# Will this change to a Trainium2 kernel pass its check?

The kernel runs 3 model parts in a row (falcon3, mt5d, qwen306) on the 8 cores of one Trainium2 chip. It is written with Tile and Bass and kept as a source tree under src/, which a build step joins into one file. The check builds it, runs it in the instruction-level simulator with the race detector on, and compares the outputs with a reference. The source before the change passes.

## The change

~~~diff
--- a/src/common/softmax.py
+++ b/src/common/softmax.py
@@ -12,6 +12,14 @@
     if other is not None:
         k.V.wait(k.V.up(k.dve.tensor_tensor(total, total, other, ALU.add)))
     return k.V.up(k.dve.reciprocal(total, total))
+def spread(k, out, sums, rows):
+    for i, r in enumerate(sums):
+        mm = k.pe.matmul(out, r.to_broadcast([128, out.shape[0]]), k.c.ident_f[:, rows], start=i == 0, stop=i == len(sums) - 1, skip_group_check=True)
+    return mm
+def over(k, out, product, sums, inverses, full, total):
+    k.V.wait(total)
+    k.V.wait(k.V.up(k.dve.reciprocal(inverses, sums)), full)
+    return k.V.up(k.dve.tensor_tensor(out, product, inverses, ALU.mult))
 def divide(k, rows, inverses, after, line=None):
     line = line or k.V
     line.wait(after)
--- a/src/mt5d/attention.py
+++ b/src/mt5d/attention.py
@@ -3,14 +3,18 @@
 from src.common.kernel import X
 from src.mt5d import qkv
 from src.mt5d.config import GROUPS, SCALE
+def masked(k):
+    p = k.m
+    for g in range(3):
+        k.pe.matmul(k.bank[3 + g][:, 0:192], k.c.ident[:], p.mask[g][:], start=True, stop=True)
 def scores(k, g):
     p = k.m
     b = k.bank[3 + g]
     k.P.wait(p.qk_in)
     for head, token, n, row in GROUPS[g]:
         half = slice(64 * head, 64 * head + 64)
-        k.pe.matmul(b[row:row + n, 0:192], p.qk[half, 0, token:token + n], p.qk[half, 1, :], start=True, stop=True)
-    return k.P.up(k.pe.matmul(b[:, 0:192], k.c.ident[:], p.mask[g][:], start=False, stop=True, skip_group_check=True))
+        mm = k.pe.matmul(b[row:row + n, 0:192], p.qk[half, 0, token:token + n], p.qk[half, 1, :], start=False, stop=True, skip_group_check=True)
+    return k.P.up(mm)
 def exps(k, g, full):
     p = k.m
     rows = k.bank[3 + g][:, 0:192]
@@ -18,32 +22,43 @@
     k.V.wait(full)
     ready = softmax.shift(k, m, SCALE, k.V.up(k.dve.reduce_max(m, rows, X)))
     return softmax.exps(k, p.p[g][:], rows, m, SCALE, r, ready)
-def turned(k, g, rows):
-    p = k.m
-    b = k.bank[g].bitcast(BF16)
+def turned(k, p, pT, banks, rows):
+    n, tiles, marks = pT.shape[0], pT.shape[1], []
     k.P.wait(rows)
-    for u in range(2):
-        full = k.pe.transpose(b[0:96, 128 * u:128 * u + 128], p.p[g][:, 96 * u:96 * u + 96], k.c.ident[:])
-    line, copy = (k.A, k.act.copy) if g == 1 else (k.V, k.dve.tensor_copy)
-    line.wait(k.P.up(full))
-    return line.up(copy(p.pT[g][:], b[0:96, 0:256].rearrange("p (u n) -> p u n", u=2)))
+    for i, (bank, lo, line, copy) in enumerate(banks):
+        hi = banks[i + 1][1] if i + 1 < len(banks) else tiles
+        b = k.bank[bank].bitcast(BF16)
+        for t in range(lo, hi):
+            full = k.pe.transpose(b[0:n, 128 * (t - lo):128 * (t - lo) + 128], p[:, n * t:n * t + n], k.c.ident[:])
+        line.wait(k.P.up(full))
+        marks.append(line.up(copy(pT[:, lo:hi, :], b[0:n, 0:128 * (hi - lo)].rearrange("p (t n) -> p t n", n=128))))
+    return marks
+def spread(k, g, sums, bank):
+    for head, token, n, row in GROUPS[g]:
+        mm = softmax.spread(k, k.bank[bank][64 * head:64 * head + 64, token:token + n], sums, slice(row, row + n))
+    return k.P.up(mm)
+def weighed(k, g, v, pT, bank, turns):
+    k.P.wait(*turns)
+    for head, token, n, row in GROUPS[g]:
+        last = pT.shape[1] - 1
+        for t in range(last + 1):
+            mm = k.pe.matmul(k.bank[bank][64 * head:64 * head + 64, token:token + n], v[:, t, 64 * head:64 * head + 64],
+                             pT[:, t, row:row + n], start=t == 0, stop=t == last, skip_group_check=True)
+    return k.P.up(mm)
 def run(k):
     p = k.m
     qkv.run(k)
+    masked(k)
     full = [scores(k, g) for g in range(3)]
     done = [exps(k, g, full[g]) for g in range(3)]
     qkv.turn_v(k)
-    total = softmax.inverse(k, p.small[:, 3:6], done[2])
-    rows = [softmax.divide(k, p.p[g][:], p.small[:, 3 + g:4 + g], total, k.A if g == 1 else None) for g in range(3)]
-    turns = [turned(k, g, rows[g]) for g in range(3)]
-    b = k.bank[7]
+    turns = []
+    for g in range(3):
+        banks = [(g, 0, k.V, k.dve.tensor_copy)] + [(3 + g, 1, k.A, k.act.copy)] * (g == 2)
+        turns.append(turned(k, p.p[g], p.pT[g], banks, done[g]))
+        total = spread(k, g, [p.small[:, 3 + g:4 + g]], 3)
     k.P.wait(p.v_in)
     for g in range(3):
-        k.P.wait(turns[g])
-        for head, token, n, row in GROUPS[g]:
-            for u in range(2):
-                mm = k.pe.matmul(b[64 * head:64 * head + 64, token:token + n], p.v[:, u, 64 * head:64 * head + 64],
-                                 p.pT[g][:, u, row:row + n], start=u == 0, stop=u == 1, skip_group_check=True)
-    k.V.wait(k.P.up(mm))
-    p.mix_in = k.V.up(k.dve.tensor_copy(p.mix[:], b[:, 0:192]))
+        mm = weighed(k, g, p.v, p.pT[g], 7, turns[g])
+    p.mix_in = softmax.over(k, p.mix[:], k.bank[7][:, 0:192], k.bank[3][:, 0:192], p.inv[:], mm, total)
 
--- a/src/mt5d/cross.py
+++ b/src/mt5d/cross.py
@@ -1,7 +1,6 @@
 from src.common import softmax
-from src.common.arena import BF16
 from src.common.kernel import X
-from src.mt5d import memory, qkv
+from src.mt5d import attention, memory, qkv
 from src.mt5d.config import GROUPS, SCALE
 def scores(k, g):
     p = k.m
@@ -20,33 +19,24 @@
     ready = softmax.shift(k, m, SCALE, k.V.up(k.dve.reduce_max(m2, b[1], X)), m2)
     softmax.exps(k, p.cp[g][:, 0:512], b[0][:], m, SCALE, r, ready)
     return softmax.exps(k, p.cp[g][:, 512:640], b[1], m, SCALE, r2, ready)
-def turned(k, g, rows):
-    p = k.m
-    b = k.bank[g].bitcast(BF16)
-    k.P.wait(rows)
-    for t in range(5):
-        full = k.pe.transpose(b[:, 128 * t:128 * t + 128], p.cp[g][:, 128 * t:128 * t + 128], k.c.ident[:])
-    line, copy = (k.A, k.act.copy) if g == 1 else (k.V, k.dve.tensor_copy)
-    line.wait(k.P.up(full))
-    return line.up(copy(p.cpT[g][:], b[:, 0:640].rearrange("p (t n) -> p t n", t=5)))
 def run(k):
     p = k.m
     k.P.wait(*p.w_in["wcq"])
-    p.qk_in = qkv.factored(k, p.qk[:, 0:1, :], k.bank[6], 1, qkv.product(k, p.wcq, k.bank[6]))
+    q = qkv.product(k, p.wcq, k.bank[6])
+    memory.values(k, 7, 0, 4)
+    p.qk_in = qkv.factored(k, p.qk[:, 0:1, :], k.bank[6], 1, q)
+    memory.take_values(k, 7, 0, 4, k.V, k.dve.tensor_copy)
     full = [scores(k, g) for g in range(3)]
+    memory.values(k, 6, 4, 5)
+    memory.take_values(k, 6, 4, 5, k.A, k.act.copy)
     done = [exps(k, g, full[g]) for g in range(3)]
-    memory.values(k, (6, 7), k.V, k.dve.tensor_copy)
-    total = softmax.inverse(k, p.small[:, 6:9], done[2], p.small[:, 9:12])
-    rows = [softmax.divide(k, p.cp[g][:], p.small[:, 6 + g:7 + g], total, k.A if g == 1 else None) for g in range(3)]
-    turns = [turned(k, g, rows[g]) for g in range(3)]
-    b = k.bank[3]
-    k.P.wait(p.cv_in)
+    turns = []
     for g in range(3):
-        k.P.wait(turns[g])
-        for head, token, n, row in GROUPS[g]:
-            for t in range(5):
-                mm = k.pe.matmul(b[64 * head:64 * head + 64, token:token + n], p.cv[:, t, 64 * head:64 * head + 64],
-                                 p.cpT[g][:, t, row:row + n], start=t == 0, stop=t == 4, skip_group_check=True)
-    k.V.wait(k.P.up(mm))
-    p.mix_in = k.V.up(k.dve.tensor_copy(p.mix[:], b[:, 0:192]))
+        banks = [(g, 0, k.V, k.dve.tensor_copy)] + [(3 + g, 2, k.A, k.act.copy)] * (g == 2)
+        turns.append(attention.turned(k, p.cp[g], p.cpT[g], banks, done[g]))
+        total = attention.spread(k, g, [p.small[:, i + g:i + g + 1] for i in (6, 9)], 3)
+    k.P.wait(*p.cv_in)
+    for g in range(3):
+        mm = attention.weighed(k, g, p.cv, p.cpT[g], 7, turns[g])
+    p.mix_in = softmax.over(k, p.mix[:], k.bank[7][:, 0:192], k.bank[3][:, 0:192], p.inv[:], mm, total)
 
--- a/src/mt5d/memory.py
+++ b/src/mt5d/memory.py
@@ -19,15 +19,16 @@
             mm = k.pe.matmul(b[:, 0:hi - lo], p.wck[:, j, :], p.memT[:, j, lo:hi], start=j == 0, stop=j == 5)
         line.wait(k.P.up(mm))
         line.up(copy(p.ck[:, lo:hi], b[:, 0:hi - lo]))
-def values(k, banks, line, copy):
+def values(k, bank, lo, hi):
+    p, b = k.m, k.bank[bank]
+    k.P.wait(*p.memT_in, *p.w_in["wcv"], *p.cv_in)
+    for t in range(lo, hi):
+        for j in range(6):
+            mm = k.pe.matmul(b[:, 128 * (t - lo):128 * (t - lo) + 128], p.memT[:, j, 128 * t:128 * t + 128], p.wcv[:, j, :],
+                             start=t == lo and j == 0, stop=j == 5, skip_group_check=True)
+    p.cv_full = k.P.up(mm)
+def take_values(k, bank, lo, hi, line, copy):
     p = k.m
-    k.P.wait(*p.memT_in, *p.w_in["wcv"])
-    for bank, lo, hi in ((banks[0], 0, 4), (banks[1], 4, 5)):
-        b = k.bank[bank]
-        for t in range(lo, hi):
-            for j in range(6):
-                mm = k.pe.matmul(b[:, 128 * (t - lo):128 * (t - lo) + 128], p.memT[:, j, 128 * t:128 * t + 128], p.wcv[:, j, :],
-                                 start=t == lo and j == 0, stop=j == 5, skip_group_check=True)
-        line.wait(k.P.up(mm))
-        p.cv_in = line.up(copy(p.cv[:, lo:hi, :], b[:, 0:128 * (hi - lo)].rearrange("p (t n) -> p t n", n=128)))
+    line.wait(p.cv_full)
+    p.cv_in.append(line.up(copy(p.cv[:, lo:hi, :], k.bank[bank][:, 0:128 * (hi - lo)].rearrange("p (t n) -> p t n", n=128))))
 
--- a/src/mt5d/plan.py
+++ b/src/mt5d/plan.py
@@ -37,6 +37,8 @@
         self.small = S.take("m_small", [128, 16], F32, live)
         self.qk = S.take("m_qk", [128, 2, 192], BF16, live)
         self.mix = S.take("m_mix", [128, 192], BF16, live)
+        self.inv = S.take("m_inv", [128, 192], F32, live)
+        self.cv_in = []
         S = a.region("S", 13, 8)
         self.vT = S.take("m_vT", [128, 192], BF16, (M_QKV, M_SELF))
         self.v = S.take("m_v", [96, 2, 128], BF16, (M_QKV, M_SELF))
~~~

## Review

The first question is which files src/ holds and where the mt5d attention, cross, memory, plan and softmax code, and the kernel class they use, are placed.

~~~text
$ wc -l src/*
    1 src/NAME
  206 src/build.py
   42 src/common/arena.py
   95 src/common/consts.py
   38 src/common/exchange.py
   24 src/common/kernel.py
   74 src/common/lines.py
   43 src/common/norms.py
   15 src/common/products.py
   18 src/common/shards.py
   20 src/common/softmax.py
    4 src/common/stages.py
   35 src/common/stream.py
    3 src/common/tokens.py
    5 src/common/warm.py
   48 src/falcon3/attention.py
    6 src/falcon3/config.py
   43 src/falcon3/down.py
   71 src/falcon3/ffn.py
  120 src/falcon3/front.py
   49 src/falcon3/load.py
   58 src/falcon3/plan.py
   31 src/falcon3/reduce.py
   45 src/falcon3/wo.py
    6 src/main.py
   48 src/mt5d/attention.py
    7 src/mt5d/config.py
   51 src/mt5d/cross.py
   43 src/mt5d/ffn.py
   30 src/mt5d/load.py
   32 src/mt5d/memory.py
   27 src/mt5d/out.py
   48 src/mt5d/plan.py
   38 src/mt5d/qkv.py
   19 src/mt5d/reduce.py
   52 src/qwen306/attention.py
   17 src/qwen306/cache.py
    5 src/qwen306/config.py
   40 src/qwen306/ffn.py
   24 src/qwen306/load.py
   46 src/qwen306/plan.py
   62 src/qwen306/qkv.py
  201 src/schedule.py
 1890 total
~~~

The listing placed the mt5d files and src/common/lines.py, arena.py, kernel.py. How does lines.py turn wait and up into semaphore waits and increments?

~~~text
$ cat -n src/common/lines.py | sed -n '1,74p'
1	class Counter:
2	    def __init__(self, k, name):
3	        self.k, self.sem, self.n, self.base, self.clocks = k, k.tc.alloc_semaphore(name), 0, 0, {}
4	        k.counters.append(self)
5	    def up(self, ins, by=1, line=None):
6	        ins.then_inc(self.sem, by)
7	        self.n += by
8	        self.clocks[self.n] = dict(line.seen)
9	        return self, self.n
10	def implies(mark, other):
11	    (who, n), (c, m) = mark, other
12	    return n >= m if who is c else who.clocks[n].get(c, 0) >= m
13	class Line(Counter):
14	    def __init__(self, k, eng, name):
15	        super().__init__(k, name)
16	        self.eng, self.seen, self.name, self.open = eng, {}, name, set()
17	    def up(self, ins):
18	        mark = super().up(ins, 1, self)
19	        for touched in self.open:
20	            self.k.section.touch(mark, *touched)
21	        self.open = set()
22	        return mark
23	    def wait(self, *marks):
24	        for m in marks:
25	            if m is None:
26	                continue
27	            who, n = m
28	            if n > who.base and n > self.seen.get(who, 0):
29	                self.eng.wait_ge(who.sem, n - who.base)
30	                for c, v in (*who.clocks[n].items(), (who, n)):
31	                    self.seen[c] = max(v, self.seen.get(c, 0))
32	class Engine:
33	    def __init__(self, line):
34	        self.line = line
35	    def __getattr__(self, name):
36	        method, line = getattr(self.line.eng, name), self.line
37	        def call(*args, **kw):
38	            named = (("out" if i == 0 else "", a) for i, a in enumerate(args))
39	            for key, a in (*named, *kw.items()):
40	                if hasattr(a, "tensor"):
41	                    line.open.add((a.tensor.name, key in ("out", "accum_out")))
42	            return method(*args, **kw)
43	        return call
44	class Section:
45	    def __init__(self, k):
46	        self.k, self.done, self.last = k, {}, {}
47	    def __enter__(self):
48	        for c in self.k.counters:
49	            c.base = c.n
50	        self.body = self.k.tc.tile_critical(done=self.done)
51	        self.body.__enter__()
52	        self.k.section = self
53	        return self
54	    def touch(self, mark, name, writes):
55	        who, n = mark
56	        self.last.setdefault((name, writes), {})[who] = n
57	    def marks(self, name):
58	        found = dict(self.last.get((name, True), {}))
59	        if not (found and name in self.k.arena.constants):
60	            for who, n in self.last.get((name, False), {}).items():
61	                found[who] = max(n, found.get(who, 0))
62	        found = list(found.items())
63	        return [m for m in found if not any(implies(o, m) for o in found if o is not m)]
64	    def __exit__(self, *exc):
65	        if exc[0] is None:
66	            for c in self.k.counters:
67	                if c.n > c.base:
68	                    self.done[c.sem, c.n - c.base] = []
69	                assert not getattr(c, "open", None), f"{c.name}: no mark behind the uses of {c.open}"
70	            for name in dict.fromkeys(name for name, _ in self.last):
71	                for who, n in self.marks(name):
72	                    self.done.setdefault((who.sem, n - who.base), []).append(self.k.arena.tensors[name][:])
73	        self.k.section = None
74	        return self.body.__exit__(*exc)
~~~

The listing gives src/mt5d/cross.py 51 lines. Which banks, columns and rows do the cross scores and exps use before the change?

~~~text
$ cat -n src/mt5d/cross.py | sed -n '1,51p'
1	from src.common import softmax
2	from src.common.arena import BF16
3	from src.common.kernel import X
4	from src.mt5d import memory, qkv
5	from src.mt5d.config import GROUPS, SCALE
6	def scores(k, g):
7	    p = k.m
8	    k.P.wait(p.qk_in)
9	    for head, token, n, row in GROUPS[g]:
10	        half = slice(64 * head, 64 * head + 64)
11	        for bank, lo, hi in ((g, 0, 512), (3 + g, 512, 640)):
12	            mm = k.pe.matmul(k.bank[bank][row:row + n, 0:hi - lo], p.qk[half, 0, token:token + n], p.ck[half, lo:hi], start=True, stop=True)
13	    return k.P.up(mm)
14	def exps(k, g, full):
15	    p = k.m
16	    b = (k.bank[g], k.bank[3 + g][:, 0:128])
17	    m, m2, r, r2 = (p.small[:, 3 * i + g:3 * i + g + 1] for i in range(4))
18	    k.V.wait(full)
19	    k.dve.reduce_max(m, b[0][:], X)
20	    ready = softmax.shift(k, m, SCALE, k.V.up(k.dve.reduce_max(m2, b[1], X)), m2)
21	    softmax.exps(k, p.cp[g][:, 0:512], b[0][:], m, SCALE, r, ready)
22	    return softmax.exps(k, p.cp[g][:, 512:640], b[1], m, SCALE, r2, ready)
23	def turned(k, g, rows):
24	    p = k.m
25	    b = k.bank[g].bitcast(BF16)
26	    k.P.wait(rows)
27	    for t in range(5):
28	        full = k.pe.transpose(b[:, 128 * t:128 * t + 128], p.cp[g][:, 128 * t:128 * t + 128], k.c.ident[:])
29	    line, copy = (k.A, k.act.copy) if g == 1 else (k.V, k.dve.tensor_copy)
30	    line.wait(k.P.up(full))
31	    return line.up(copy(p.cpT[g][:], b[:, 0:640].rearrange("p (t n) -> p t n", t=5)))
32	def run(k):
33	    p = k.m
34	    k.P.wait(*p.w_in["wcq"])
35	    p.qk_in = qkv.factored(k, p.qk[:, 0:1, :], k.bank[6], 1, qkv.product(k, p.wcq, k.bank[6]))
36	    full = [scores(k, g) for g in range(3)]
37	    done = [exps(k, g, full[g]) for g in range(3)]
38	    memory.values(k, (6, 7), k.V, k.dve.tensor_copy)
39	    total = softmax.inverse(k, p.small[:, 6:9], done[2], p.small[:, 9:12])
40	    rows = [softmax.divide(k, p.cp[g][:], p.small[:, 6 + g:7 + g], total, k.A if g == 1 else None) for g in range(3)]
41	    turns = [turned(k, g, rows[g]) for g in range(3)]
42	    b = k.bank[3]
43	    k.P.wait(p.cv_in)
44	    for g in range(3):
45	        k.P.wait(turns[g])
46	        for head, token, n, row in GROUPS[g]:
47	            for t in range(5):
48	                mm = k.pe.matmul(b[64 * head:64 * head + 64, token:token + n], p.cv[:, t, 64 * head:64 * head + 64],
49	                                 p.cpT[g][:, t, row:row + n], start=t == 0, stop=t == 4, skip_group_check=True)
50	    k.V.wait(k.P.up(mm))
51	    p.mix_in = k.V.up(k.dve.tensor_copy(p.mix[:], b[:, 0:192]))
~~~

The listing gives src/mt5d/qkv.py 38 lines. Which banks do product, factored and turn_v use, and which waits do they hold?

~~~text
$ cat -n src/mt5d/qkv.py | sed -n '1,38p'
1	from src.common.arena import BF16
2	from src.common.kernel import ALU
3	def begin(k, y0):
4	    p = k.m
5	    p.norm.begin(k.f.y0T[:, 0:6, 0:24], "mt5d_g_a", y0, p.h)
6	def masks(k):
7	    p, c = k.m, k.c
8	    for g in range(3):
9	        mask = k.dve.tensor_scalar(p.mask[g][:], c.key_at[:], c.tok[:, g:g + 1], -1.0e30, ALU.is_gt, ALU.mult)
10	    k.V.up(mask)
11	def send(k):
12	    k.x.gather(k.m.h_all[:], k.m.h[:].rearrange("p i n -> p (i n)"), "R p f -> S p R f")
13	def send_factors(k):
14	    k.x.gather(k.m.r_all[:], k.m.r[:], "R p f -> S p R f")
15	def product(k, w, b, at=0):
16	    p = k.m
17	    for j in range(6):
18	        mm = k.pe.matmul(b[:, at:at + 192].rearrange("p (r n) -> p r n", r=8), w[:, j, :], p.h_all[:, :, 24 * j:24 * j + 24],
19	                         start=at == 0 and j == 0, stop=j == 5, skip_group_check=True)
20	    return k.P.up(mm)
21	def factored(k, out, b, n, full):
22	    k.V.wait(full)
23	    r = k.m.r_all[:].rearrange("p r n -> p (r n)").unsqueeze(1).to_broadcast([128, n, 192])
24	    return k.V.up(k.dve.tensor_tensor(out, b[:, 0:192 * n].rearrange("p (i n) -> p i n", i=n), r, ALU.mult))
25	def run(k):
26	    p = k.m
27	    k.P.wait(*p.w_in["wq"], *p.w_in["wk"], *p.w_in["wv"])
28	    product(k, p.wq, k.bank[0])
29	    p.qk_in = factored(k, p.qk[:], k.bank[0], 2, product(k, p.wk, k.bank[0], 192))
30	    p.vT_in = factored(k, p.vT[:].unsqueeze(1), k.bank[1], 1, product(k, p.wv, k.bank[1]))
31	def turn_v(k):
32	    p = k.m
33	    b = k.bank[6].bitcast(BF16)
34	    k.P.wait(p.vT_in)
35	    for u in range(2):
36	        full = k.pe.transpose(b[0:96, 128 * u:128 * u + 128], p.vT[:, 96 * u:96 * u + 96], k.c.ident[:])
37	    k.A.wait(k.P.up(full))
38	    p.v_in = k.A.up(k.act.copy(p.v[:], b[0:96, 0:256].rearrange("p (u n) -> p u n", u=2)))
~~~

The listing gives src/schedule.py 201 lines. The hazards are masked without the qk_in wait on banks 3 to 5, bank 7 and bank 6 reused by values, bank 3 overwritten by spread, start and zero semantics, and sums read by PE. Which calls share the attention and cross sections?

~~~text
$ cat -n src/schedule.py | sed -n '72,150p'
72	def mt5d(k):
73	    p = k.m
74	    with Section(k):
75	        qkv.masks(k)
76	        down.others(k, 6)
77	        down.product(k, (6,))
78	    with Section(k):
79	        tables(k, LN_EXP)
80	        qkv.begin(k, reduce.add_up(k, 0, 4))
81	        down.product(k, (8,), by_dve=True)
82	    qkv.send(k)
83	    with Section(k):
84	        k.w.hold(p.norm.factors(k.bank[5]))
85	        m_load.memory(k)
86	        m_load.memory_columns(k, "ck")
87	        m_load.cross_attention(k)
88	        down.product(k, (9,))
89	    qkv.send_factors(k)
90	    with Section(k):
91	        down.product(k, (7, 10))
92	    with Section(k):
93	        m_attention.run(k)
94	        k.w.hold(*out.parts(k, "wo", (0, 1, 2)))
95	        m_load.paired(k, "gate", "w_gate")
96	        m_load.paired(k, "up", "w_up")
97	    out.send(k)
98	    with Section(k):
99	        memory.turn(k, (5, 6, 7, 0, 3))
100	    with Section(k):
101	        out.take(k, 4, k.f.y0T[:, 0:6, 0:24])
102	        p.norm.begin(p.x[:], "mt5d_g_c", p.x_in, p.h)
103	        down.product(k, (12,), by_dve=True)
104	        q_attention.zeros(k)
105	    qkv.send(k)
106	    with Section(k):
107	        p.norm.factors(k.bank[5])
108	        memory.keys(k, (1, 2))
109	    qkv.send_factors(k)
110	    down.send_rest(k, 0, 160)
111	    with Section(k):
112	        k.w.hold_sent(p.h)
113	        m_load.plain(k, "down", "w_down")
114	        q_load.keys(k, 0, 8)
115	        q_load.front(k, "q")
116	        cross.run(k)
117	        k.w.hold(*out.parts(k, "wco", (4, 5, 6)))
118	        q_load.front(k, "kv")
119	    out.send(k)
120	    with Section(k):
121	        down.product(k, (11, 13))
122	        k.turner.run(k, 6, (5, 6, 7))
123	    with Section(k):
124	        out.take(k, 5, p.x[:])
125	        p.norm.begin(p.x[:], "mt5d_g_m", p.x_in, p.h)
126	        down.product(k, (14,), by_dve=True)
127	    qkv.send(k)
128	    with Section(k):
129	        p.norm.factors(k.bank[1])
130	        tables(k, GELU)
131	        down.product(k, (15,))
132	    qkv.send_factors(k)
133	    down.send_rest(k, 160, 368)
134	    with Section(k):
135	        k.w.hold_sent(p.h)
136	        q_load.values(k, 0, 6)
137	        k.turner.run(k, 6, (4, 5, 6))
138	    with Section(k):
139	        k.w.hold(m_ffn.run(k))
140	        q_load.values(k, 6, 8)
141	        q_load.rest(k)
142	    m_ffn.send_next(k)
143	    out.send(k)
144	def qwen306(k):
145	    p = k.q
146	    with Section(k):
147	        tables(k, LN_EXP)
148	        k.turner.run(k, 4, (0, 1, 2))
149	        reduce.rows(k, (5, 6), reduce.add_up(k, 1, 3))
150	    reduce.send(k)
~~~

The cross code walks GROUPS of head, token, n and row. Which tuples does src/mt5d/config.py give, and do they cover all 128 rows of each bank and all 2 by 192 outputs?

~~~text
$ grep -rnE . src/mt5d/config.py
1:DIM = 768
2:TILES = 6
3:OWN = 24
4:TOKENS = 192
5:ACTIVE = 6
6:SCALE = 0.125
7:GROUPS = (((0, 0, 128, 0),), ((0, 128, 64, 0), (1, 0, 64, 64)), ((1, 64, 128, 0),))
~~~

masked runs inside attention.run, in the Section of schedule.py lines 92 to 96, which also holds out.parts and two m_load.paired calls, behind a Section with down.product at 90 and 91; the GROUPS tuples sum to 128 rows per group and cover columns 0 to 191 of both halves. Does out.parts wait for mix_in before it writes banks 0 to 2 and 4 to 6?

~~~text
$ cat -n src/mt5d/out.py | sed -n '1,27p'
1	from src.common.kernel import ACT, ALU
2	from src.common.products import added
3	from src.common.tokens import pairs
4	def parts(k, name, banks):
5	    p, ready = k.m, []
6	    w, flag = getattr(p, name), k.c.core[:, 0:1]
7	    k.P.wait(p.mix_in, *p.w_in[name])
8	    for u, bank in enumerate(banks):
9	        b = k.bank[bank]
10	        for i in range(2):
11	            mm = k.pe.matmul(b[:, 192 * i:192 * i + 192], w[:, pairs(2 * u + i)], p.mix[:], start=i == 0, stop=True, skip_group_check=True)
12	        full = k.P.up(mm)
13	        for i in range(2):
14	            out, src = p.part[:, :, 2 * u + i, :], b[:, 192 * i:192 * i + 192].rearrange("p (s n) -> p s n", s=8)
15	            if u == 0 or u == 2 and i == 0:
16	                k.V.wait(full)
17	                free = k.V.up(k.dve.tensor_scalar(out, src, flag, None, ALU.mult))
18	            else:
19	                k.A.wait(full, free if u == 2 else None)
20	                ready.append(k.A.up(k.act.activation(out, src, ACT.Copy, scale=flag)))
21	    return free, ready[-1]
22	def send(k):
23	    k.x.scatter(k.m.part_in[:], k.m.part[:].rearrange("p s i n -> p s (i n)"), "R p S f -> S p R f")
24	def take(k, bank, x):
25	    p = k.m
26	    k.V.wait(added(k, k.bank[bank][:, 0:144], lambda s: p.part_in[:, s, :]))
27	    p.x_in = k.V.up(k.dve.tensor_tensor(p.x[:], k.bank[bank][:, 0:144].rearrange("p (i n) -> p i n", i=6), x, ALU.add))
~~~

out.py line 7 waits mix_in before banks 0 to 2 or 4 to 6 are written. The spread matmul is float32 with a stationary operand of step zero, 128 rows and 64 columns. Does any page in docs state limits of float32 matmuls, or of the start flag and its zero region?

~~~text
$ grep -rnE '(start=|zero region|pending|fp32|float32|FP32|F32).*(matmul|bank|PSUM|PE)|(matmul|PSUM|bank).*(start=|fp32|FP32|float32|pending)' docs
(library or docs, not printed)
~~~

The docs grep pointed to memories/02-psum.md 107 to 139, where line 139 names a case that never accumulates. Which case is it, and does it touch the start=False matmuls of spread or scores?

~~~text
$ cat -n docs/trainium-docs/memories/02-psum.md | sed -n '107,180p'
(library or docs, not printed)
~~~

The PSUM page limits the never-accumulating case (line 139) to PE transposes of 1 or 2 bytes, and lines 111 to 112 let mask then start=False scores add. The docs grep did not settle how critical bodies are ordered against each other. Do the docs state what a tile_critical waits for at its entry, and what its done argument changes?

~~~text
$ grep -rnE 'tile_critical|wait_critical_data_deps' docs
(library or docs, not printed)
~~~

The grep pointed to programming-models/02-tile.md 118 to 155. With done, where do a section's engines wait for earlier writers and readers of banks and masks?

~~~text
$ cat -n docs/trainium-docs/programming-models/02-tile.md | sed -n '116,160p'
(library or docs, not printed)
~~~

Line 153 of the Tile page answers the question: in a body with done=, Tile holds an instruction back behind what came before on the tensors that this instruction touches, so masked is ordered against the users of its banks and masks in earlier Sections. Does src/ hold to_broadcast operands or float32 stationary operands in matmuls?

~~~text
$ grep -rnE 'to_broadcast|turn\[|ones_f|def (front|keys|plain|paired)|k\.pe\.matmul.*pair' src
src/qwen306/ffn.py:22:    wide = p.r[:].unsqueeze(1).to_broadcast([128, 6, 16])
src/qwen306/load.py:1:def paired(k, name, source):
src/qwen306/load.py:5:def plain(k, name, source):
src/qwen306/load.py:14:def keys(k, lo, hi):
src/qwen306/load.py:16:def front(k, names):
src/qwen306/qkv.py:39:    total = k.P.up(k.pe.matmul(n[:, 0:48], c.ones_f[:], p.usq[:], start=True, stop=True))
src/qwen306/qkv.py:41:    half = k.P.up(k.pe.matmul(r[:, 0:48], c.turn[:], p.u[:], start=True, stop=True))
src/qwen306/qkv.py:43:    wide = p.r[:].unsqueeze(1).to_broadcast([128, 3, 16])
src/common/products.py:2:def plain(i):
src/common/consts.py:22:        self.ones_f, self.ones = take("ones_f", [128, 128], F32), take("ones", [128, 128], BF16)
src/common/consts.py:65:        g.memset(self.ones_f[:], 1.0)
src/common/consts.py:88:        minus = k.V.up(v.tensor_scalar(self.turn[:], self.gap[:], -64.0, -1.0, ALU.is_equal, ALU.mult))
src/common/consts.py:90:        v.scalar_tensor_tensor(self.turn[:], self.gap[:], 64.0, self.turn[:], ALU.is_equal, ALU.add)
src/common/norms.py:11:    mm = k.P.up(k.pe.matmul(bank[:, 0:128], c.ones_f[:], diag[:, t, :], start=True, stop=True))
src/common/norms.py:22:        wide = k.c.col(gain).unsqueeze(3).to_broadcast([128, r, 2, self.tokens])
src/mt5d/memory.py:13:def keys(k, banks):
src/mt5d/ffn.py:25:            mm = k.pe.matmul(b[:, 16 * i:16 * i + 16], p.down[:, j, pairs(i)], p.hid[:, j, 0:16], start=i == 0 and j == 0, stop=j == 1,
src/mt5d/ffn.py:33:                mm = k.pe.matmul(b[:, 192 * (i % 2):192 * (i % 2) + 192], p.down[:, j, pairs(i)], p.hid[:, j, :],
src/mt5d/load.py:2:def plain(k, name, source):
src/mt5d/load.py:5:def paired(k, name, source):
src/mt5d/qkv.py:23:    r = k.m.r_all[:].rearrange("p r n -> p (r n)").unsqueeze(1).to_broadcast([128, n, 192])
src/mt5d/out.py:11:            mm = k.pe.matmul(b[:, 192 * i:192 * i + 192], w[:, pairs(2 * u + i)], p.mix[:], start=i == 0, stop=True, skip_group_check=True)
src/falcon3/down.py:15:    return k.pe.matmul(k.bank[i % 4][:, 0:n], p.down[part][:, j, pairs(i - DOWN[part])], p.hid[:, j, 0:n], start=j == 0, stop=j == 7)
src/falcon3/down.py:20:            mm = k.pe.matmul(b[:, 64 * i:64 * i + 64], p.down[0][:, j, pairs(i)], p.hid[:, j, 192:256], start=i == 0 and j == 0, stop=j == 7,
src/falcon3/front.py:20:            gain = p.gain[:, 4 * q:4 * q + 4].unsqueeze(2).to_broadcast([128, 4, 128])
src/falcon3/front.py:38:    gain = k.c.col("falcon3_g_m").rearrange("p r m -> p (r m)").unsqueeze(2).to_broadcast([128, 2, 256])
src/falcon3/front.py:47:def plain_tables(k):
src/falcon3/front.py:66:    return k.V.up(k.dve.tensor_tensor(p.tables[:], p.plain[:], p.rbc[:].unsqueeze(1).to_broadcast([128, 2, 256]), ALU.mult))
src/falcon3/front.py:91:    k.dve.tensor_tensor(p.t1[:, :, half], b, tables[:, 0, half].unsqueeze(1).to_broadcast([128, 2, 128]), ALU.mult)
src/falcon3/front.py:92:    both = k.V.up(k.dve.tensor_tensor(p.t2[:, :, half], b, tables[:, 1, half].unsqueeze(1).to_broadcast([128, 2, 128]), ALU.mult))
src/falcon3/ffn.py:8:        mm = k.pe.matmul(b[:, 256 + t:257 + t], p.ssq_all[:, 128 * t:128 * t + 128], k.c.ones_f[0:8, 0:1], start=True, stop=True)
src/falcon3/ffn.py:29:                                        p.rbc[:].unsqueeze(1).to_broadcast([128, 2, 256]), ALU.mult))
src/falcon3/load.py:10:def paired(k, tensor, name, lo, hi):
src/falcon3/wo.py:9:            mm = k.pe.matmul(b[:, 128 * m:128 * m + 128], p.wo[:, j, pairs(m)], p.mix_all[t][:, j // 2, 128 * (j % 2):128 * (j % 2) + 128],
~~~

The grep over src/ shows broadcast views on the vector side; no matmul line with one was found, so that use and the handling in build.py stay open. Does the changed kernel pass?

## Verdict

1. The change delays the softmax division until after the value product, seeds masks first and moves the value projection earlier.
2. Masks: attention.run shares the Section of lines 92 to 96 with out.parts and two m_load.paired calls, and Tile orders earlier bank and mask users. mask start=True sets the bits; start=False scores add. GROUPS rows 0:64, 64:128 and 0:128 are quadrant-aligned.
3. Bank 3: spread follows turned, whose P.wait(done[g]) covers the ACT read and, through clocks (lines.py 28 to 31), the reduce_max. Both sums are complete; their matmuls are adjacent, so no other start clears the bits between.
4. Banks 5, 6, 7 in cross: done[2] precedes the bank 5 transposes. cv_in from DVE follows factored, so it frees bank 6; both cv_in marks precede weighed. out.parts waits for mix_in (out.py 7).
5. No wait cycle appears: DVE takes bank 7 before exps, and ACT takes bank 6 after PE values, whose wait names memT_in, wcv and the cv_in mark of DVE, none of them from a later step.
6. Values: for each GROUPS tuple spread yields the sums of rows row to row + n - 1 in columns token to token + n - 1 of the head's 64 partitions; GROUPS cover all 192 columns for both heads.
7. Open: the zero-step float32 stationary operand and the module joining in build.py were not read in code; both likely work. This risk weighs most; likely outcome: passes.

Forecast: passes.

## The check

~~~text
tile_stack_falcon3_mt5d_qwen306.py: 41 modules, 1742 lines
Relative error of output 0 in the simulator: 4.505e-03
Relative error of output 1 in the simulator: 7.334e-03
Relative error of output 2 in the simulator: 7.323e-03
1 passed
~~~

## What the pass rests on

The check passed, so the zero-step float32 operand and the module joining, open before, are both accepted; why they are is not shown. The new consumer over reads bank 3 on DVE just behind the PE. If its wait on the spread mark is dropped, does the race detector see it?

The wait k.V.wait(total) in softmax.over orders the DVE reciprocal of bank 3 behind the last spread matmul on PE. The marks DVE waited for earlier end at the first transposes of group 2 in turned; the group 2 spread follows those on PE, and the wait for full comes only after the reciprocal is issued. Without the wait, the reciprocal in the self-attention Section reads bank 3 with no order against the PE writes of group 2, so the race detector should report a data race between DVE and PE.

~~~diff
--- a/src/common/softmax.py
+++ b/src/common/softmax.py
@@ -17,7 +17,6 @@
         mm = k.pe.matmul(out, r.to_broadcast([128, out.shape[0]]), k.c.ident_f[:, rows], start=i == 0, stop=i == len(sums) - 1, skip_group_check=True)
     return mm
 def over(k, out, product, sums, inverses, full, total):
-    k.V.wait(total)
     k.V.wait(k.V.up(k.dve.reciprocal(inverses, sums)), full)
     return k.V.up(k.dve.tensor_tensor(out, product, inverses, ALU.mult))
 def divide(k, rows, inverses, after, line=None):
~~~

Likely a data race: the build should succeed and the run should stop with RaceCondition on bank 3, between the PE spread matmul and the DVE reciprocal of softmax.over, called from self-attention.

~~~text
tile_stack_falcon3_mt5d_qwen306.py: 41 modules, 1741 lines
E   concourse.bass_interp.WorkerRaceCondition: Worker process crashed during simulation: 1 (exit code 1), 3 (exit code 1), 4 (exit code 1), 5 (exit code 1), 6 (exit code 1), 7 (exit code 1), 8 (exit code 1)
E   Worker 1 raised bass_rust.PsumBankConflict: PSUM bank conflict (core 0): DVE READ(bank3) and the earlier PE WRITE(bank3) both use PSUM bank 3, partitions 64-95, and nothing orders them: the earlier instruction is PE instruction #959 and engine DVE is only synchronized with PE instructions through #957. Two engines may not access one 2048-byte PSUM bank within the same 32-partition quadrant at the same time, reads included and whether or not their bytes overlap (here partitions 64-127 on PE and 0-127 on DVE): the bank is one single-ported RAM per partition and the hardware does not arbitrate. On trn2 the NEFF runs to completion and NRT reports TRAINIUM_NC_ERROR_TYPE_PSUM_COLLISION (NRT_EXEC_COMPLETED_WITH_ERR, code 1004), a colliding read can return corrupted data and a colliding Activation or DVE write is mostly dropped; measured for every pairing of a PE write, an Activation read or write and a DVE read or write in one block, clean across quadrants and across banks. Order the two with a semaphore wait, or put them on different banks. (neuron-cc's scheduler fences such pairs, in 
E   Prior Instruction I-1867 :  PE Matmult out=[dt.float32@bank3_set+32832:[[512, 64], [1, 128]]] in=[dt.float32@timed_kernel/c_ident_f_95_set:[[128, 128], [1, 128]], dt.float32@timed_kernel/m_small_208_set+5:[[16, 128], [0, 64]]] start_tensor_calc=True stop_tensor_calc=True tile_size=(128, 64) tile_position=(0, 64)  update:S[pe]++1 layer=timed_kernel
E   Current Instruction I-1881 : DVE Reciprocal out=[dt.float32@timed_kernel/m_inv_211_set:[[192, 128], [1, 192]]] in=[dt.float32@bank3_set:[[512, 128], [1, 192]]]  update:S[dve]++1 layer=timed_kernel
E   Prior WRITE AP: PhysicalAccessPattern(ap=[[512, 64], [1, 128]], offset=32832, dtype=dt.float32, dynamic_ap_info=None, memref='bank3', memsetref='bank3_set', shape_register=None, bass_ap=None)
E   Current READ AP: PhysicalAccessPattern(ap=[[512, 128], [1, 192]], offset=0, dtype=dt.float32, dynamic_ap_info=None, memref='bank3', memsetref='bank3_set', shape_register=None, bass_ap=None)
E   Prior Instruction Traceback:
E     File "test_sim_stack_falcon3_mt5d_qwen306.py", line 1161, in test_tile_stack_falcon3_mt5d_qwen306
E       _rtest()
E     File "test_sim_stack_falcon3_mt5d_qwen306.py", line 867, in test_tile_stack_falcon3_mt5d_qwen306
E       _ret = tile_stack_falcon3_mt5d_qwen306_kernel(tc, ins, outs)
E     File "src/main.py:6, in tile_stack_falcon3_mt5d_qwen306_kernel
E       schedule__run(tc, ins, outs)
E     File "src/schedule.py:199, in schedule__run
E       schedule__mt5d(k)
E     File "src/schedule.py:93, in schedule__mt5d
E       mt5d_attention__run(k)
E     File "src/mt5d/attention.py:59, in mt5d_attention__run
E       total = mt5d_attention__spread(k, g, [p.small[:, 3 + g:4 + g]], 3)
E     File "src/mt5d/attention.py:38, in mt5d_attention__spread
E       mm = common_softmax__spread(k, k.bank[bank][64 * head:64 * head + 64, token:token + n], sums, slice(row, row + n))
E     File "src/common/softmax.py:17, in common_softmax__spread
E       mm = k.pe.matmul(out, r.to_broadcast([128, out.shape[0]]), k.c.ident_f[:, rows], start=i == 0, stop=i == len(sums) - 1, skip_group_check=True)
E     File "src/common/lines.py:42, in call
E       return method(*args, **kw)
E   Current Instruction Traceback:
E     File "test_sim_stack_falcon3_mt5d_qwen306.py", line 1161, in test_tile_stack_falcon3_mt5d_qwen306
E       _rtest()
E     File "test_sim_stack_falcon3_mt5d_qwen306.py", line 867, in test_tile_stack_falcon3_mt5d_qwen306
E       _ret = tile_stack_falcon3_mt5d_qwen306_kernel(tc, ins, outs)
E     File "src/main.py:6, in tile_stack_falcon3_mt5d_qwen306_kernel
E       schedule__run(tc, ins, outs)
E     File "src/schedule.py:199, in schedule__run
E       schedule__mt5d(k)
E     File "src/schedule.py:93, in schedule__mt5d
E       mt5d_attention__run(k)
E     File "src/mt5d/attention.py:63, in mt5d_attention__run
E       p.mix_in = common_softmax__over(k, p.mix[:], k.bank[7][:, 0:192], k.bank[3][:, 0:192], p.inv[:], mm, total)
E     File "src/common/softmax.py:20, in common_softmax__over
E       k.V.wait(k.V.up(k.dve.reciprocal(inverses, sums)), full)
E     File "src/common/lines.py:42, in call
E       return method(*args, **kw)
E   (The other workers' errors are in this exception's `raised`, and on stderr.)
1 failed
~~~

## Why

In softmax.over, the DVE reciprocal reads bank 3 after k.V.wait(total), the mark of group 2's last spread matmul on PE. The changed kernel passed with this wait. Without it, worker 1 stopped in self-attention: DVE was synchronized with PE only through instruction #957, while the write to bank 3 was #959. That run isolates this wait in self-attention; no run isolates the one in cross or the waits on done[g], cv_in and qk_in.

The try named the place but slipped on the error: it expected RaceCondition, while worker 1 raised PsumBankConflict.

In mt5d's self-attention and cross, before the change and in the version that passed, DVE read each bank that p.mix is formed from after a wait covering PE's last matmul into it; with that wait removed for bank 3, the check failed.

Read before the verdict: src/common/lines.py:1-74, src/mt5d/cross.py:1-51, src/mt5d/qkv.py:1-38, src/schedule.py:72-150, src/mt5d/out.py:1-27, docs/trainium-docs/memories/02-psum.md:107-180, docs/trainium-docs/programming-models/02-tile.md:116-160.
